# Will this change to a Trainium2 kernel pass its check?

The kernel runs 4 model parts in a row (falcon, t5enc, olmo, t5dec) on the 8 cores of one Trainium2 chip. It is written with Tile and Bass and kept as a source tree under src/, which a build step joins into one file. The check builds it, runs it in the instruction-level simulator with the race detector on, and compares the outputs with a reference. The source before the change passes.

## The change

~~~diff
--- a/src/common/psum.py
+++ b/src/common/psum.py
@@ -11,7 +11,8 @@
 def columns_of_row(nc, out, row, one, **how):
     n = row.shape[1]
     for k in range(n):
-        accumulate(nc, out[:, k : k + 1], [(row[:, k, :], one)], start=k == 0, stop=k == n - 1, **how)
+        last = accumulate(nc, out[:, k : k + 1], [(row[:, k, :], one)], start=k == 0, stop=k == n - 1, **how)
+    return last
 def transposes(nc, out, blocks, ident):
     for n, block in enumerate(blocks):
         last = nc.tensor.transpose(out[:, n, :], block, ident)
--- a/src/falcon/plan.py
+++ b/src/falcon/plan.py
@@ -12,7 +12,7 @@
     h_in=108,
     w_o=32,
     mix_in=48,
-    h2=64,
+    h2=64, ga_ba_raw=64,
     x2=80,
     mix_src=88,
     x=0, xn=8, h=16, w_qkv=124, v=148, ka=153, qa=161, pt=169, mix=181, junk=182,
--- a/src/falcon/project.py
+++ b/src/falcon/project.py
@@ -26,7 +26,7 @@
         src = cut_in(x[:], P)
         if chunks < KD:
             src = src[:, :, bass.ds((k.rank_on(nc.vector) % (KD // chunks)) * chunks, chunks)]
-        nc.vector.tensor_scalar(xn[:], src, mv[:, 0:1], rs[:], ALU.subtract, ALU.mult)
+        return nc.vector.tensor_scalar(xn[:], src, mv[:, 0:1], rs[:], ALU.subtract, ALU.mult)
     cost = 0.75 if chunks == KD else 0.07 + chunks * P / 2000.0
     return xn, k.op(f"norm{tag}", {"dve": (cost, norm)}, [ready], prio, scope=scope)
 def plan_turn(k, tag, xn, normed, dst, gains, prio, ways):
--- a/src/falcon/start.py
+++ b/src/falcon/start.py
@@ -2,11 +2,12 @@
 from concourse import bass
 from src.common.base import ACTF, ALU, F32, P, cut_in, flat
 from src.common.constants import causal
-from src.common.norms import in_runs, on_all
+from src.common.norms import on_all
+from src.common.ordering import follow
 from src.common.planner import Later, mm_us
-from src.common.psum import accumulate, affine, idle
+from src.common.psum import accumulate, affine, columns_of_row, idle
 from src.common.stream import Load
-from src.falcon.config import HC, KD, T
+from src.falcon.config import D, HC, KD, T
 def plan_start(k):
     nc, op = k.nc, k.op
     k.ident = k.const.ident
@@ -17,14 +18,24 @@
     )
     k.ready_ident = op("ident", {"pool": (0.7, k.const.make_first)}, prio=0)
     k.ready_pid_act = op("pid_act", {"act": (2.3, lambda: k.rank_on(nc.scalar))}, prio=-1)
-    op("warm_up", {"pe": (7.0, lambda: warm_up(18))}, [k.ready_ident], prio=-1)
+    op("warm_up", {"pe": (5.8, lambda: warm_up(15))}, [k.ready_ident], prio=-1)
     pid = op("pid_dve", {"dve": (2.0, lambda: k.rank_on(nc.vector))}, prio=-1)
-    raw = k.tile("ga_ba_raw", [P, 2, KD])
+    raw = k.tile("ga_ba_raw", [1, 2, D])
     ab = k.tile("ga_ba", [P, 2, KD], F32)
+    one = k.tile("one", [1, 1])
+    turned = Later(lambda: k.psum("pv", (P, 2 * KD), name="ga_ba_t"))
     def rows():
-        return [Load(raw[:, i, :], in_runs(k.ins[name][:]), [raw[:]]) for i, name in enumerate(("g_a", "b_a"))]
-    loaded = k.load("ga_ba", 0.1, rows, prio=0.12)
-    c = op("ga_ba", {"dve": (0.1, lambda: nc.vector.tensor_copy(ab[:], raw[:]))}, [loaded], 0.1)
+        nc.gpsimd.memset(one[:], 1.0)
+        return [Load(raw[:, i, :], k.ins[name][:].unsqueeze(0), [raw[:]]) for i, name in enumerate(("g_a", "b_a"))]
+    def turn():
+        out = turned.open()
+        for i in range(2):
+            row = raw[:, i, :].rearrange("o (p k) -> o k p", k=KD)
+            last = columns_of_row(nc, out[:, KD * i : KD * i + KD], row, one[:])
+        return last
+    loaded = k.load("ga_ba", 0.01, rows, prio=0.05)
+    t = op("turn_ga_ba", {"pe": (2.1, turn)}, [loaded], 0.1, opens="pv")
+    c = op("ga_ba", {"dve": (0.15, lambda: nc.vector.tensor_copy(flat(ab[:]), turned[:]))}, [t], 0.1, closes=[t])
     k.put_vectors(("g_a", "b_a"), flat(ab[:]), KD, c)
     for tag, n in (("q", 4), ("h", 8)):
         own = k.tile("ga_ba_" + tag, [P, 2, n], F32)
@@ -37,13 +48,17 @@
     nc, op = k.nc, k.op
     k.ka = k.tile("ka", [P, 2, 2, T])
     k.qa = k.tile("qa", [P, 2, 2, T])
-    def zero_ka(n):
-        return lambda: nc.gpsimd.memset(k.ka[:, n // 4, n // 2 % 2, n % 2 * T // 2 : (n % 2 + 1) * T // 2], 0.0)
+    def zero_ka(n, behind):
+        def emit():
+            inst = nc.gpsimd.memset(k.ka[:, n // 4, n // 2 % 2, n % 2 * T // 2 : (n % 2 + 1) * T // 2], 0.0)
+            for one in behind:
+                follow(k.tc, inst.ins, one.last.ins, "the port of SBUF")
+        return emit
     def zero_qa(pair):
         src = k.ident[:].unsqueeze(1).broadcast_to((P, 2 * T // P, P))
         dst = k.qa[:, pair, :, :].rearrange("p e (a b) -> p (e a) b", b=P)
         return lambda: nc.scalar.activation(dst, src, ACTF.Copy, scale=0.0)
-    piece = lambda n, deps: op(f"zero_ka{n}", {"pool": (0.46, zero_ka(n))}, [k.ready_ident, *deps], prio=0.7)
+    piece = lambda n, deps: op(f"zero_ka{n}", {"pool": (0.46, zero_ka(n, deps))}, [k.ready_ident, *deps], prio=0.7)
     k.zeroed = [piece(n, []) for n in range(4)]
     k.zeroed += [op(f"zero_qa{n}", {"act": (1.9, zero_qa(n))}, [k.ready_ident], prio=0.1) for n in range(2)]
     k.zero_rest = lambda after: k.zeroed.extend(piece(n, [after]) for n in range(4, 8))
--- a/src/falcon/tokens.py
+++ b/src/falcon/tokens.py
@@ -53,7 +53,7 @@
         return k.turned
     at = normalize(0, (("s0", "dve"), ("s1", "act")))
     pace = k.stats[0][1]
-    load_local(1, 1, 0.2, pace)
+    load_local(1, 1, 0.37, pace)
     for n in (1, 2):
         plan_loads_qkv(k, n, pace)
     k.keep_warm("warm_k", 2, [k.turned], 19.9)
@@ -61,7 +61,7 @@
     k.load_vectors(("b_k", "b_q", "b_v"), "s1", k.ready_ident, at[KD - 1], 0.5, 0.9)
     turned = normalize_share("q", 4, k.h_mid, 0.6, at[0], 11.0)
     plan_alibi(k, after=turned)
-    project(0, at, after=k.keep_warm("warm_q", 4, [turned], 0.6))
+    project(0, at)
     at = normalize(1, (("pv", "dve"), ("pv", "act")), after=turned)
     project(1, at)
     normalize_share("h", 8, k.h_in, 2.5, at[0], 15.0)
~~~

## Review

The diff moves ga_ba_raw to a one-partition row of 2 by D at offset 64 in src/falcon/plan.py, turns it on the PE into a pv tile, and adds follow edges to zero_ka. Which offsets, sizes and neighbours does src/falcon/plan.py give around 64 before the change?

~~~text
$ cat -n src/falcon/plan.py | sed -n '1,80p'
1	from src.common.arena import places
2	from src.common.base import F32, KB, P, flat
3	from src.common.exchange import Block
4	from src.common.handover import Rows
5	from src.common.plan import TOP
6	from src.falcon.config import D, DC, KD, NS
7	HEAP = (189, 201.875)
8	SPAN = (0, TOP)
9	PLACES = places(dict(
10	    w_up0=92, w_up1=108,
11	    x_late=92,
12	    h_in=108,
13	    w_o=32,
14	    mix_in=48,
15	    h2=64,
16	    x2=80,
17	    mix_src=88,
18	    x=0, xn=8, h=16, w_qkv=124, v=148, ka=153, qa=161, pt=169, mix=181, junk=182,
19	    w_up2=0, w_up3=16, w_down1=124, w_down2=140, recv=156, part=168, rest=181,
20	))
21	BANKS = dict(acc=(0, 1), s0=(2,), s1=(3,), st=(4,), pv=(6, 7))
22	SLOTS = range(NS)
23	ATTENTION = Block(
24	    ["q", "h", *(f"{kind}{s}" for kind in ("mix", "st", "h2_") for s in SLOTS)], groups=["q", "h", "late", "h2"]
25	)
26	def down_order(s):
27	    if s < NS - 1:
28	        return [(i, 0, DC) for i in (1, 2, 3, 0)]
29	    others = lambda lo, n: [(i, lo, n) for i in (1, 2, 3)]
30	    own = [(0, lo, P) for lo in range(0, DC, P)]
31	    return [*others(0, 256), own[0], *others(256, 128), *others(384, 128), *own[1:]]
32	def down_tags(s):
33	    return "acc s0 acc s1".split() if s < NS - 1 else "acc s0 acc s1 acc s0 acc pv pv s0 acc s1 acc".split()
34	DOWN = Block(
35	    [f"part{s}_{i}_{lo}" if i else f"rows{s}.{lo}" for s in SLOTS for i, lo, _ in down_order(s)],
36	    groups=["parts", "rows"],
37	)
38	def attention_landings(k):
39	    k.h_mid = k.tile("h_mid", [P, 8, KD // 4 * P], at="h", plus=8 * KB)
40	    k.h_in = k.tile("h_in", [P, 8, KD // 2 * P])
41	    k.mix_in = k.several("mix_in", NS, [P, 8, 2, P])
42	    k.h2 = k.several("h2", NS, [P, 4, 4, P])
43	    k.st2 = k.several("st2", NS, [P, 4, 6], F32)
44	    return [t[:] for t in (k.h_mid, k.h_in, *k.mix_in, *k.h2, *k.st2)]
45	def down_landings(k):
46	    k.landed = k.several("rows", NS, [P, 8, DC], at="w_o")
47	    k.own_rows = [*k.several("own_rows", NS - 1, [P, DC], at="mix_src"), k.landed[NS - 1][:, 0, :]]
48	    k.rows = Rows([flat(t[:]) for t in k.landed[: NS - 1]], 2, D)
49	    k.recv = k.several("recv", NS, [P, 3, DC])
50	    return [t[:] for t in (*k.recv, *k.landed)]
~~~

The plan places ga_ba_raw and h2 both at 64, with h2 listed at lines 38 to 44 as a landing tile of the attention exchange. Hazards named so far: remote h2 writes against the row reads, mistimed zero_ka edges. The offsets in src/falcon/plan.py need the sizes of h2 and the landing tiles. Which lines of src/ define tile placement, follow and landing registration?

~~~text
$ grep -rnE 'columns_of_row|def follow|in_runs|attention_landings|def places|def several|def tile|class .*Arena|ga_ba|zero_rest|zeroed|^(D|KD|NS|T|HC|DC)\b|def accumulate|def on_all' src
src/main.py:16:def tile_stack_falcon_t5_olmo_t5dec_kernel(tc, ins, outs):
src/common/arena.py:27:class Arena:
src/common/arena.py:58:    def tile(self, name, shape, dtype=BF16, at=None, plus=0, bufs=1):
src/common/arena.py:64:    def several(self, name, n, shape, dtype=BF16, at=None):
src/common/arena.py:98:def places(kib):
src/common/psum.py:2:def accumulate(nc, out, pairs, start=True, stop=True, each=None, **how):
src/common/psum.py:11:def columns_of_row(nc, out, row, one, **how):
src/common/norms.py:2:from src.common.psum import accumulate, affine, columns_of_row
src/common/norms.py:27:def in_runs(vector):
src/common/norms.py:29:def on_all(vector, n):
src/common/norms.py:32:    columns_of_row(nc, ps, row, one)
src/common/ordering.py:3:def follow(tc, inst, earlier, reason):
src/t5dec/config.py:3:T = 128
src/t5dec/config.py:4:D = 2048
src/t5dec/config.py:11:KD = D // P
src/olmo/config.py:3:T = 256
src/olmo/config.py:5:D = 2048
src/olmo/tiles.py:38:def tiles(s, x):
src/falcon/tokens.py:60:    k.zero_rest(k.x_done[0])
src/falcon/config.py:2:T, D, FF = 1024, 2048, 8192
src/falcon/config.py:5:KD = D // P
src/falcon/config.py:6:NS = 4
src/falcon/config.py:7:HC = 4
src/falcon/config.py:9:DC = D // 4
src/falcon/start.py:5:from src.common.norms import in_runs, on_all
src/falcon/start.py:22:    raw = k.tile("ga_ba_raw", [P, 2, KD])
src/falcon/start.py:23:    ab = k.tile("ga_ba", [P, 2, KD], F32)
src/falcon/start.py:25:        return [Load(raw[:, i, :], in_runs(k.ins[name][:]), [raw[:]]) for i, name in enumerate(("g_a", "b_a"))]
src/falcon/start.py:26:    loaded = k.load("ga_ba", 0.1, rows, prio=0.12)
src/falcon/start.py:27:    c = op("ga_ba", {"dve": (0.1, lambda: nc.vector.tensor_copy(ab[:], raw[:]))}, [loaded], 0.1)
src/falcon/start.py:30:        own = k.tile("ga_ba_" + tag, [P, 2, n], F32)
src/falcon/start.py:47:    k.zeroed = [piece(n, []) for n in range(4)]
src/falcon/start.py:48:    k.zeroed += [op(f"zero_qa{n}", {"act": (1.9, zero_qa(n))}, [k.ready_ident], prio=0.1) for n in range(2)]
src/falcon/start.py:49:    k.zero_rest = lambda after: k.zeroed.extend(piece(n, [after]) for n in range(4, 8))
src/falcon/start.py:88:    kr = op("key_rows", {"pool": (2.4, key_rows)}, [*k.zeroed, after], prio=2, lag=3.0)
src/falcon/start.py:93:    fi = [op(f"fill_qa{p}{e}", {"dve": (0.5, fill(p, e))}, [cc, *k.zeroed], prio=3) for p in range(2) for e in range(2)]
src/falcon/project.py:98:        return k.op(name, ways, [*deps, k.ready_vec[bias], *k.zeroed], 9, closes=closes, scope=scope)
src/falcon/plan.py:38:def attention_landings(k):
src/falcon/kernel.py:9:from src.falcon.plan import ATTENTION, BANKS, DOWN, HEAP, PLACES, SPAN, attention_landings, down_landings
src/falcon/kernel.py:21:    k.ex.open(ATTENTION, attention_landings(k))
(45 lines in all)
~~~

The grep gave D as 2048 and NS as 4; h2 starts at 64 and the raw row lies at the same place; h2 takes steps of 4 times 4 times 128 times 2, that is 4096 bytes, so the raw row of 2 times 2048 times 2 bytes lies over h2_0 and h2_1. In which order does src/falcon/kernel.py allocate these two?

~~~text
$ cat -n src/falcon/kernel.py | sed -n '1,70p'
1	from src.common.arena import in_bytes
2	from src.common.base import P
3	from src.common.planner import PlannedLayer
4	from src.common.sections import Relay
5	from src.falcon.attention import plan_attention, plan_exchange_mix
6	from src.falcon.config import NB, NS
7	from src.falcon.mlp import plan_down, plan_load_w_down, plan_load_w_up, plan_up
8	from src.falcon.oproj_ln2 import plan_ln2, plan_loads_o, plan_o_proj
9	from src.falcon.plan import ATTENTION, BANKS, DOWN, HEAP, PLACES, SPAN, attention_landings, down_landings
10	from src.falcon.start import plan_start, plan_zero_scores
11	from src.falcon.tokens import plan_ln1_qkv
12	def make(program):
13	    k = PlannedLayer(program, "falcon", 0, PLACES, BANKS)
14	    k.space.take(*in_bytes(SPAN))
15	    k.space.heap(*in_bytes(HEAP))
16	    k.space.take_banks()
17	    return k
18	def attend_and_up(k):
19	    k.w_up, k.ready_up, k.w_down, k.ready_down = {}, {}, {}, {}
20	    k.hid, k.hid_ready, k.up_read = {}, {}, {}
21	    k.ex.open(ATTENTION, attention_landings(k))
22	    plan_start(k)
23	    plan_zero_scores(k)
24	    plan_ln1_qkv(k)
25	    plan_loads_o(k)
26	    k.junk = [(t, None) for t in k.several("junk", 2, [P, 512])]
27	    mix_src = k.several("mix_src", NS, [P, 2, 2, P])
28	    mixed = [plan_attention(k, j, mix_src[j // 2]) for j in range(NB)]
29	    sent = [plan_exchange_mix(k, s, mix_src[s], mixed[2 * s : 2 * s + 2]) for s in range(NS)]
30	    stats = [plan_o_proj(k, s, sent[s]) for s in range(NS)]
31	    k.h2_in = [plan_ln2(k, s, stats[s]) for s in range(NS)]
32	    qkv = lambda b: [k.k_done[b], k.q_done[b], k.v_done[b], k.v_done[b + 1]]
33	    plan_load_w_up(k, 0, k.x_read, 1.3, pace=k.k_done[4])
34	    plan_load_w_up(k, 2, [*k.x2_ready, k.x_done[1]], 1.4, pace=k.k_done[4])
35	    plan_load_w_up(k, 3, qkv(0) + qkv(2), 1.5, pace=k.k_done[4])
36	    plan_load_w_up(k, 1, qkv(4) + qkv(6), 1.6)
37	    for s in range(NS):
38	        after = [k.last_exp]
39	        if s:
40	            after.append(k.settle(f"settle_h2_{s - 1}", "h2", k.h2_in[s - 1], 8.0, 8.5))
41	        plan_up(k, s, [k.h2_in[s], k.o_done[2]], after)
42	    plan_load_w_down(k, 1, qkv(6), 1.7, pace=k.hid_ready[1][1])
43	    plan_load_w_down(k, 2, mixed, 1.8)
44	    plan_load_w_down(k, 3, k.up_read[3][0:1], 1.9)
45	    plan_load_w_down(k, 0, k.up_read[3][1:2], 2.0)
46	    k.plan.run()
47	    k.ex.close()
48	def down(k, early):
49	    k.ex.open(DOWN, down_landings(k))
50	    k.relay = Relay(k.tc, "down", ("summed", "copied"))
51	    for s in range(NS):
52	        plan_down(k, s)
53	    k.early(early, 70)
54	    k.plan.run()
55	    k.ex.close()
~~~

Line 21 of src/falcon/kernel.py opens the exchange on h2 before line 22 allocates ga_ba_raw over the same bytes. What does src/common/exchange.py do with the landing tiles at open?

~~~text
$ cat -n src/common/exchange.py | sed -n '1,80p'
1	from contextlib import ExitStack
2	from concourse import bass
3	from src.common.base import CORES, ENG, WHOLE_CHIP
4	from src.common.ordering import note_own_send, skip_own_sends, skip_triggers
5	from src.common.routes import address, arms
6	BY_RANK = dict(repeat="R p f -> S p R f")
7	ROWS = dict(repeat="R p f -> S (R p) f")
8	SPREAD = dict(repeat="R (i j) f -> S (R i) (j f)", sizes={"i": 16, "j": 8})
9	class Block:
10	    def __init__(self, sets, groups=(), like=()):
11	        self.sets, self.groups, self.like = list(sets), list(groups), dict(like)
12	        assert len(set(self.sets)) == len(self.sets) and set(self.like) <= set(self.sets)
13	        self.slots = len(self.sets) - len(self.like) + len(self.groups)
14	class Set:
15	    def __init__(self, slot):
16	        self.slot, self.triggers = slot, []
17	        self.forget()
18	    def expect(self, count, into, ranks=range(CORES)):
19	        for rank in ranks:
20	            self.owed[rank] += count
21	            self.into[rank].append(into)
22	    def forget(self):
23	        self.owed, self.into = dict.fromkeys(range(CORES), 0), {r: [] for r in range(CORES)}
24	class Group:
25	    def __init__(self, slot):
26	        self.slot, self.due, self.sources = slot, dict.fromkeys(range(CORES), 0), {r: [] for r in range(CORES)}
27	    def note(self, rank, source, count):
28	        self.due[rank] += count
29	        self.sources[rank].append(source)
30	class Exchange:
31	    def __init__(self, tc):
32	        self.tc, self.nc, self.cc, self._open = tc, tc.nc, None, None
33	    def open(self, block, landings):
34	        assert self._open is None, "the block before is still open"
35	        self._open, landings = ExitStack(), list(landings)
36	        self.cc = self._open.enter_context(
37	            self.tc.collective(replica_groups=WHOLE_CHIP, sems=block.slots, shared_outs=landings)
38	        )
39	        free, self._sets = iter(self.cc.sems), {}
40	        for name in block.sets:
41	            shared = name in block.like
42	            self._sets[name] = Set(self._sets[block.like[name]].slot if shared else next(free))
43	        self._groups = {name: Group(next(free)) for name in block.groups}
44	    def close(self):
45	        for name in self._groups:
46	            self.settle(name)
47	        owing = [name for name, one in self._sets.items() if any(one.owed.values())]
48	        assert not owing, f"nobody awaits {owing}"
49	        self._open.close()
50	        self._open = None
51	    def broadcast(self, name, dst, src, *, group=None, **pattern):
52	        one, group = self._sets[name], group and self._groups[group]
53	        one.expect(self.cc.remote_dma_broadcast_einops(
54	            dst, src, remote_sem=one.slot, local_sem=group.slot if group else None, **pattern
55	        ), dst)
56	        one.triggers.append(self.cc.last_trigger.ins)
57	        note_own_send(self.tc, self.cc.last_trigger.ins)
58	        if group:
59	            for rank in range(CORES):
60	                group.note(rank, src, self.nc.gpsimd.remote_dma_broadcast_local_sem_inc)
61	    def arrive(self, name, into=None, hold=False):
62	        one = self._sets[name]
63	        owed, landed = set(one.owed.values()), one.into[0]
64	        assert len(owed) == 1, f"{name} brings the cores different counts: {one.owed}"
65	        one.forget()
66	        return self.cc.wait_inc(one.slot, *owed, acquire=landed if into is None else into, block_collective=hold)
67	    def arrive_on(self, rank, *names):
68	        for one in (self._sets[name] for name in names):
69	            self.cc.wait_inc(one.slot, one.owed[rank], acquire=one.into[rank])
70	    def forget(self, *names):
71	        for name in names:
72	            self._sets[name].forget()
73	    def gather(self, name, dst, src, **how):
74	        self.broadcast(name, dst, src, **how)
75	        return self.arrive(name)
76	    def skip_own(self, name, inst):
77	        skip_triggers(self.tc, inst.ins, self._sets[name].triggers)
78	    def send(self, name, moves, *, group=None, then=None, apart=False):
79	        group, plans = group and self._groups[group], {rank: moves(rank) for rank in range(CORES)}
80	        set_of = lambda rank: self._sets[name(rank) if callable(name) else name]
~~~

src/common/exchange.py line 37 hands the landings to tc.collective as shared_outs, and arrive calls wait_inc with an acquire on the landing. Which lines of the library define collective and shared_outs?

~~~text
$ grep -rnE 'shared_outs|def collective' lib/concourse
(library or docs, not printed)
~~~

The grep pointed to lib/concourse/tile.py line 2266 for the definition of collective, and line 692 for the record that keeps shared_outs. Which lines of the docs speak of a tile placed at an explicit offset over another live tile?

~~~text
$ grep -rnE 'offset=|overlap|explicit offset|displace|same bytes|reuse' docs
(library or docs, not printed)
~~~

The docs grep pointed to docs/trainium-docs/programming-models/02-tile.md line 48, where tiles placed with offset= may overlap, and the first write of one is held back until all use of previously written tiles on those bytes is over. What exactly does that section promise for overlapping tiles and their order?

~~~text
$ cat -n docs/trainium-docs/programming-models/02-tile.md | sed -n '26,85p'
(library or docs, not printed)
~~~

By line 48 the first write of a tile comes after all use of previously written tiles on those bytes; by line 62 an instruction whose input tile and output tile share bytes makes the compile end in a deadlock. Whether opening the collective counts as a write of h2_0 therefore decides; what does the code behind collective in lib/concourse/tile.py do with shared_outs?

~~~text
$ cat -n lib/concourse/tile.py | sed -n '2342,2421p'
(library or docs, not printed)
~~~

By the docstring the shared APs go with the first of the barrier's steps, except on HBM pairs; line 37 of src/common/exchange.py passes WHOLE_CHIP, so h2_0 and h2_1 are likely claimed at the open, ahead of the raw row's load: hazard one, a slot cycle. Do the docs say what a tile named in shared_outs does to another tile that shares its bytes?

~~~text
$ grep -rnE 'shared_outs|entry barrier.*tile|landing.*(tile|bytes)' docs
(library or docs, not printed)
~~~

docs/trainium-docs/programming-models/02-tile.md line 87, in the section on pool reuse waits, counts other cores' writes into a tile among the users that Tile does not see, and has the signal that allows them list the tile, in its release= or in tc.collective(shared_outs=...); that the open then claims h2_0 is likely, not stated there. The planner decides in which program order the raw row's load comes; does src/common/planner.py fix a schedule and give last on an operation?

~~~text
$ cat -n src/common/planner.py | sed -n '1,80p'
1	from contextlib import nullcontext
2	from src.common.arena import Turns
3	from src.common.base import BF16, F32, P
4	from src.common.layer import Layer
5	from src.common.norms import as_rows
6	from src.common.psum import accumulate, affine
7	def mm_us(n, count=1):
8	    return count * max(n / 1950.0 + 0.0005, 0.026)
9	def act_us(n, scaled=False):
10	    return (0.27 if scaled else 0.18) + n / 1200.0
11	def dve_us(n, rate=1):
12	    return 0.07 + n / (960.0 * rate)
13	SEM_US = 0.12
14	class Op:
15	    __slots__ = ("name", "ways", "deps", "prio", "opens", "closes", "lag", "end", "seq", "engine", "last", "scope")
16	    def __init__(self, name, ways, deps, prio, opens, closes, lag, seq, scope):
17	        self.name, self.ways, self.prio, self.lag, self.scope = name, ways, prio, lag, scope
18	        self.opens = (opens,) if isinstance(opens, str) else opens or ()
19	        self.closes = [c if isinstance(c, tuple) else (c, c.opens[0]) for c in closes]
20	        self.deps = [d for d in deps if d is not None]
21	        self.seq, self.end, self.engine, self.last = seq, None, None, None
22	class Planner:
23	    def __init__(self, nc, banks):
24	        self.nc, self.ops, self.clock = nc, [], {}
25	        self.slots = {tag: [0.0] * n for tag, n in banks.items()}
26	        self.turn = {tag: 0 for tag in banks}
27	        self.log = []
28	    def op(self, name, ways, deps=(), prio=0, opens=None, closes=(), lag=SEM_US, scope=None):
29	        one = Op(name, ways, deps, prio, opens, list(closes), lag, len(self.ops), scope)
30	        self.ops.append(one)
31	        return one
32	    def _start(self, o, eng):
33	        ready = 0.0
34	        for d in o.deps:
35	            ready = max(ready, d.end + (d.lag if d.engine != eng else 0.0))
36	        for tag in o.opens:
37	            slot = self.slots[tag][self.turn[tag]]
38	            if slot is None:
39	                return None
40	            ready = max(ready, slot)
41	        return max(ready, self.clock.get(eng, 0.0))
42	    def _pick(self, avail):
43	        first, able = {}, {}
44	        for o in avail:
45	            found = [(s + cost, s, eng) for eng, (cost, _) in o.ways.items() if (s := self._start(o, eng)) is not None]
46	            if found:
47	                _, start, eng = min(found)
48	                able.setdefault(eng, []).append((start, o))
49	                first[eng] = min(first.get(eng, start), start)
50	        assert able, "planner: every available op waits for a PSUM bank, such as " + avail[0].name
51	        eng = min(first, key=first.get)
52	        start, o = min(
53	            ((start, o) for start, o in able[eng] if start <= first[eng] + 0.02), key=lambda so: (so[1].prio, so[1].seq)
54	        )
55	        return o, eng, start
56	    def run(self):
57	        waits, users, avail, held = {}, {}, [], {}
58	        for o in self.ops:
59	            pending = [d for d in o.deps if d.end is None]
60	            for d in pending:
61	                users.setdefault(d, []).append(o)
62	            if pending:
63	                waits[o] = len(pending)
64	            else:
65	                avail.append(o)
66	        self.ops = []
67	        while avail:
68	            o, eng, start = self._pick(avail)
69	            avail.remove(o)
70	            for tag in o.opens:
71	                turn = self.turn[tag]
72	                held[o, tag], self.slots[tag][turn] = turn, None
73	                self.turn[tag] = (turn + 1) % len(self.slots[tag])
74	            cost, emit = o.ways[eng]
75	            o.engine, o.end = eng, start + cost
76	            self.clock[eng] = o.end
77	            self.log.append((start, o.end, eng, o.name))
78	            with self.nc.named_scope(o.scope) if o.scope else nullcontext():
79	                o.last = emit()
80	            for opener, tag in o.closes:
~~~

The planner calls emit in planned order inside run (line 79), and last takes the emitted value, so norm's new return feeds follow; line 21 of src/falcon/kernel.py opens the exchange before that run. Does src/ fix the program order for Tile's scheduler?

~~~text
$ grep -rnE 'manual_schedule|tile_pool|sbuf_pool|psum_pool|TileContext|priority|reuse_waits|falcon\.(make|attend)|attend_and_up|\.ex\.open|in_order' src
src/main.py:17:    with tc.sbuf_pool(name="arena", bufs=1) as sbuf, tc.psum_pool(name="banks", bufs=1) as psum, tc.manual_schedule():
src/main.py:20:    a = falcon.make(program)
src/main.py:21:    falcon.attend_and_up(a)
src/t5dec/kernel.py:61:    st.ex.open(SETS, [*(t[:] for t in landings), before.out_all])
src/olmo/kernel.py:26:    s.ex.open(sets(tail.sets), landings(s, tail.landings))
src/falcon/kernel.py:18:def attend_and_up(k):
src/falcon/kernel.py:21:    k.ex.open(ATTENTION, attention_landings(k))
src/falcon/kernel.py:49:    k.ex.open(DOWN, down_landings(k))
src/t5enc/kernel.py:38:    e.ex.open(SETS, landings(e))
~~~

src/main.py line 17 opens tc.manual_schedule, and the falcon open is emitted before the planned run. Which lines of src/falcon read, write or send into h2 and x2 after the start, to close the cycle?

~~~text
$ grep -rnE '\bh2\b|k\.x2|"x2"|x2_ready|h2_in|in_runs|"late"' src/falcon
src/falcon/start.py:5:from src.common.norms import in_runs, on_all
src/falcon/start.py:25:        return [Load(raw[:, i, :], in_runs(k.ins[name][:]), [raw[:]]) for i, name in enumerate(("g_a", "b_a"))]
src/falcon/mlp.py:29:        hid = k.tile(f"hid{s}", [P, KF, P], at="h2", plus=(s - 1) * 4 * KB)
src/falcon/mlp.py:35:            return lambda: [(w(d), k.h2[s][:, d // 4, d % 4, :]) for d in range(KD)]
src/falcon/mlp.py:50:    add_bias = lambda: nc.vector.tensor_tensor(rest[:], k.x2[s][:], k.b_down[:], ALU.add)
src/falcon/plan.py:15:    h2=64,
src/falcon/plan.py:24:    ["q", "h", *(f"{kind}{s}" for kind in ("mix", "st", "h2_") for s in SLOTS)], groups=["q", "h", "late", "h2"]
src/falcon/plan.py:42:    k.h2 = k.several("h2", NS, [P, 4, 4, P])
src/falcon/plan.py:44:    return [t[:] for t in (k.h_mid, k.h_in, *k.mix_in, *k.h2, *k.st2)]
src/falcon/attention.py:124:        k.ex.send(f"mix{s}", moves, group="late")
src/falcon/oproj_ln2.py:11:    nc, k.x2, k.x2_ready, k.o_done = k.nc, [], [], {}
src/falcon/oproj_ln2.py:27:        x2 = k.tile(f"x2_{s}", [P, DC], F32, at="x2", plus=s * 2 * KB)
src/falcon/oproj_ln2.py:34:        k.x2.append(x2)
src/falcon/oproj_ln2.py:35:        k.x2_ready.append(k.op(f"x2_{s}", {"dve": (0.6, add)}, [ld, bias, k.k_done[2]], 9))
src/falcon/oproj_ln2.py:44:    add = lambda: nc.vector.tensor_tensor(k.x2[s][:], acc[:], k.x2[s][:], ALU.add)
src/falcon/oproj_ln2.py:45:    stats = lambda: nc.vector.bn_stats(k.st2[s][:, 0, :], k.x2[s][:])
src/falcon/oproj_ln2.py:46:    a = k.op(f"{tag}.add", {"dve": (0.7, add)}, [k.o_done[s], k.x2_ready[s]], 8, closes=[first], scope=tag)
src/falcon/oproj_ln2.py:48:    send = lambda: share_in_die(k.ex, f"st{s}", k.st2[s], NEAR_ENGINES, "late")
src/falcon/oproj_ln2.py:58:        nc.vector.tensor_scalar(xn[:], k.x2[s][:], mv[:, 0:1], rs[:], ALU.subtract, ALU.mult)
src/falcon/oproj_ln2.py:64:            affine(nc, "act", k.h2[s][:, 0, i, :], tp[:, i, :], k.column("g_m", i), k.column("b_m", i))
src/falcon/oproj_ln2.py:68:    send = lambda: share_in_die(k.ex, f"h2_{s}", k.h2[s], ALL_ENGINES, "h2")
src/falcon/kernel.py:31:    k.h2_in = [plan_ln2(k, s, stats[s]) for s in range(NS)]
src/falcon/kernel.py:34:    plan_load_w_up(k, 2, [*k.x2_ready, k.x_done[1]], 1.4, pace=k.k_done[4])
src/falcon/kernel.py:40:            after.append(k.settle(f"settle_h2_{s - 1}", "h2", k.h2_in[s - 1], 8.0, 8.5))
src/falcon/kernel.py:41:        plan_up(k, s, [k.h2_in[s], k.o_done[2]], after)
~~~

Lines 64 and 68 of src/falcon/oproj_ln2.py write and send h2, which follow the projections, and src/falcon/mlp.py line 35 reads h2, so h2_0 ends far behind the turned row. The slot cycle on 64 KB weighs most; the start flag in the shared pv bank and the scheduler's compiled slot code stay unread. Does the check stop on a wait cycle?

## Verdict

1. The change replaces the [P, 2, KD] ga_ba_raw, which had no entry in PLACES, by a [1, 2, D] row at 64 KB (2 x 2048 x 2 = 8192 bytes, 64 to 72 KB). In src/falcon/plan.py, h2 starts there in steps of 4 x 4 x 128 x 2 = 4096 bytes, so the row covers h2_0 and h2_1.
2. src/falcon/kernel.py line 21 opens the exchange with h2 among the shared_outs (src/common/exchange.py line 37), before plan_start and plan.run. By the docstring in lib/concourse/tile.py the shared APs go with the first of the barrier's steps, except on HBM pairs, so the open likely claims h2_0 and h2_1.
3. The raw load follows in plan.run. By 02-tile.md line 48 its first write is held back until all use of previously written tiles on those bytes is over; these are h2_0 and h2_1 if the open counts as a write of them, which is likely.
4. Those last uses (oproj_ln2.py lines 64 and 68, mlp.py line 35) come after LN1, which needs ga_ba, which needs the turned row: a cycle.
5. zero_ka's follow points at x_done emitted earlier by planner dependency, with norm now returning its instruction; likely closed. hid at h2 (mlp.py line 29) and x2 at 80 KB do not reach the row early.
6. Open: start in the second columns_of_row run of one pv bank, the dropped warm_q order, and the compiled slot rule. The cycle weighs most.

Forecast: deadlock.

## The check

~~~text
tile_stack_falcon_t5_olmo_t5dec.py: 49 modules, 3458 lines
E   concourse.bass_interp.DeadlockException: Deadlock detected!
E   Tile ga_ba_raw_124 (needed by I-25815, InstRemoteWaitInc from src/common/stream.py:27) is waiting for a slot of tag 'offset=65536 bytes=8192 bufs=1 align_bytes=32' of pool 'arena' (bufs=1); live tiles on the bytes of that tag's free slots: h20_113, h21_114.
E   If tiles on the same bytes must be live at the same time, give one of them other bytes, for example with offset= or a larger ring window.
Core 0 deadlocked waiting for tile slot ga_ba_raw_124 (space=SB, bytes=1048576, tag=Some("offset=65536 bytes=8192 bufs=1 align_bytes=32_arena_95")) in I-25815
(cores stuck: [0]; every core's waits and its program are in check.log)
1 failed
~~~

## Finding the cause

The check did stop at the build: ga_ba_raw waits for the slot that h20 and h21 hold at offset 65536. A place for 8192 bytes with no landing tile is sought, and x2 at 80 KB is a candidate. When are the x2 tiles first written in src/falcon/oproj_ln2.py, and behind which operations?

~~~text
$ cat -n src/falcon/oproj_ln2.py | sed -n '8,50p'
8	from src.falcon.config import DC, FC, NS
9	from src.falcon.project import plan_rstd
10	def plan_loads_o(k):
11	    nc, k.x2, k.x2_ready, k.o_done = k.nc, [], [], {}
12	    k.w_o = k.several("w_o", 8, [P, 2, DC])
13	    place = lambda: (k.rank_on(nc.sync) // 4, k.rank_on(nc.sync) % 4)
14	    def load_w_o(i):
15	        def loads():
16	            g, _ = place()
17	            gi = g * -1 + 1 if i & 4 else g
18	            row = (gi * 4 + k.in_die(nc.sync, i & 3)) * FC
19	            return [Load(k.w_o[i][:], k.ins["w_o"][bass.ds(row, FC), :].rearrange("(f p) n -> p f n", p=P))]
20	        return loads
21	    k.ready_w_o = [k.load(f"w_o{i}", 0.25, load_w_o(i), prio=1.2, pace=k.k_done[4]) for i in range(8)]
22	    b_o, k.b_down = k.tile("b_o", [P, DC], at="x", plus=4 * KB), k.tile("b_down", [P, DC])
23	    biases = lambda: [Load(t[:], on_all(k.ins[n][:], DC)) for t, n in ((b_o, "b_o"), (k.b_down, "b_down"))]
24	    bias = k.load("biases", 0.25, biases, [k.x_done[1]], prio=1.1)
25	    for s in range(NS):
26	        xs = k.tile(f"xs{s}", [P, DC], at="x", plus=s * KB)
27	        x2 = k.tile(f"x2_{s}", [P, DC], F32, at="x2", plus=s * 2 * KB)
28	        def load(s=s, xs=xs):
29	            g, c = place()
30	            return [Load(xs[:], k.ins["x"][bass.ds((g + 2 * s) * P, P), bass.ds(c * DC, DC)])]
31	        def add(xs=xs, x2=x2):
32	            nc.vector.tensor_tensor(x2[:], xs[:], b_o[:], ALU.add)
33	        ld = k.load(f"xs{s}", 0.13, load, [k.x_done[0]], prio=1.1)
34	        k.x2.append(x2)
35	        k.x2_ready.append(k.op(f"x2_{s}", {"dve": (0.6, add)}, [ld, bias, k.k_done[2]], 9))
36	def plan_o_proj(k, s, arrived):
37	    nc, tag = k.nc, f"o{s}"
38	    where = "acc" if s < NS - 1 else "s0"
39	    acc = Later(lambda: k.psum(where, (P, DC), name="o"))
40	    pairs = lambda i: lambda: [(k.mix_in[s][:, i, f, :], k.w_o[i][:, f, :]) for f in range(2)]
41	    prio = 27 if s == 0 else 30 + s
42	    pieces = [(lambda t: t[:], pairs(i), [arrived, k.ready_w_o[i]], i == 0, i == 7, prio) for i in range(8)]
43	    first, k.o_done[s] = k.sum_in_pieces(tag, acc, where, tag, pieces, mm_us(DC, 2))
44	    add = lambda: nc.vector.tensor_tensor(k.x2[s][:], acc[:], k.x2[s][:], ALU.add)
45	    stats = lambda: nc.vector.bn_stats(k.st2[s][:, 0, :], k.x2[s][:])
46	    a = k.op(f"{tag}.add", {"dve": (0.7, add)}, [k.o_done[s], k.x2_ready[s]], 8, closes=[first], scope=tag)
47	    b = k.op(f"{tag}.stats", {"dve": (0.6, stats)}, [a], 8, scope=tag)
48	    send = lambda: share_in_die(k.ex, f"st{s}", k.st2[s], NEAR_ENGINES, "late")
49	    return k.send(f"send_st{s}", send, [b], 7, (8.0, 12.0, 13.0, 11.0)[s])
50	def plan_ln2(k, s, arrived):
~~~

Line 32 of src/falcon/oproj_ln2.py writes x2 first on the DVE, in the op of line 35 behind k_done[2] and so after the LayerNorm gains; the x2 tiles of 4 times 2 KB end at 88 KB. Which tiles of src/falcon are placed with at= or plus=, and could any other of them reach 80 to 88 KB?

~~~text
$ grep -rnE 'at=|plus=|k\.several\(|_heap|space\.(take|drop)|end_heap' src/falcon
src/falcon/tokens.py:13:        x[b] = k.tile(f"x{b}", [P, D], at="x", plus=b * 4 * KB)
src/falcon/tokens.py:21:        x[tag] = k.tile(f"x{tag}", [P, D], at="x_late", plus=plus)
src/falcon/tokens.py:31:    h0 = k.tile("h0", [P, 2, KD, P], at="h")
src/falcon/tokens.py:46:        own = k.tile("own_" + tag, [P, n, P], at="x_late", plus={"q": 8, "h": 10}[tag] * KB)
src/falcon/start.py:70:    k.m_cols = k.several("m_cols", 2, [P, 2, P])
src/falcon/mlp.py:11:    w = k.w_up[q] = k.several(f"w_up{q}", 4, [P, 4, 512])
src/falcon/mlp.py:18:    w = k.w_down[i] = k.several(f"w_down{i}", 4, [P, 4, DC], at=("w_up1", "w_down1", "w_down2", "w_up0")[i])
src/falcon/mlp.py:29:        hid = k.tile(f"hid{s}", [P, KF, P], at="h2", plus=(s - 1) * 4 * KB)
src/falcon/mlp.py:49:    rest = k.tile(f"rest{s}", [P, DC], F32, at="rest", plus=s * 2 * KB)
src/falcon/mlp.py:75:    part = k.tile(f"part{s}_{i}_{lo}", [P, width], at="part", plus=((3 * s + i - 1) * DC + lo) * 2)
src/falcon/project.py:18:    xn = k.tile(f"xn_{tag}", [P, P, chunks], at=key, plus=plus)
src/falcon/project.py:59:            w = k.tile(f"{name}_sb{part}", [P, size, FC], at="w_qkv", plus=(8 * n + 4 * part) * KB)
src/falcon/plan.py:39:    k.h_mid = k.tile("h_mid", [P, 8, KD // 4 * P], at="h", plus=8 * KB)
src/falcon/plan.py:41:    k.mix_in = k.several("mix_in", NS, [P, 8, 2, P])
src/falcon/plan.py:42:    k.h2 = k.several("h2", NS, [P, 4, 4, P])
src/falcon/plan.py:43:    k.st2 = k.several("st2", NS, [P, 4, 6], F32)
src/falcon/plan.py:46:    k.landed = k.several("rows", NS, [P, 8, DC], at="w_o")
src/falcon/plan.py:47:    k.own_rows = [*k.several("own_rows", NS - 1, [P, DC], at="mix_src"), k.landed[NS - 1][:, 0, :]]
src/falcon/plan.py:49:    k.recv = k.several("recv", NS, [P, 3, DC])
src/falcon/oproj_ln2.py:12:    k.w_o = k.several("w_o", 8, [P, 2, DC])
src/falcon/oproj_ln2.py:22:    b_o, k.b_down = k.tile("b_o", [P, DC], at="x", plus=4 * KB), k.tile("b_down", [P, DC])
src/falcon/oproj_ln2.py:26:        xs = k.tile(f"xs{s}", [P, DC], at="x", plus=s * KB)
src/falcon/oproj_ln2.py:27:        x2 = k.tile(f"x2_{s}", [P, DC], F32, at="x2", plus=s * 2 * KB)
src/falcon/kernel.py:14:    k.space.take(*in_bytes(SPAN))
src/falcon/kernel.py:16:    k.space.take_banks()
src/falcon/kernel.py:26:    k.junk = [(t, None) for t in k.several("junk", 2, [P, 512])]
src/falcon/kernel.py:27:    mix_src = k.several("mix_src", NS, [P, 2, 2, P])
~~~

The list shows x2 itself at 80, hid from 64 in steps of 4 KB, and xn of src/falcon/project.py line 18 under a key and plus not yet seen. Can xn reach 80 KB?

~~~text
$ cat -n src/falcon/project.py | sed -n '10,62p'
10	    a = k.op(name + "_ve", {"dve": (0.1, lambda: affine(nc, "dve", ve[:], mv[:, 1:2], bias=EPS))}, [after], prio)
11	    power = lambda: rsqrt_on_pool(nc, out[:], ve[:], k.const.minus_half[:, 0:1])
12	    return out, k.op(name, {"pool": (0.6, power)}, [a, k.ready_ident], prio)
13	def plan_ln1_block(k, tag, x, loaded, prio, chunks=KD, after=None):
14	    nc, scope = k.nc, f"ln1_{tag}"
15	    st = k.tile("ln1_st", [P, 4, 6], F32, bufs=2)
16	    mv = k.tile("ln1_mv", [P, 2], F32, bufs=2)
17	    key, plus = {0: ("xn", 0), 1: ("xn", 4 * KB), "q": ("x_late", 12 * KB), "h": ("x_late", 14 * KB)}[tag]
18	    xn = k.tile(f"xn_{tag}", [P, P, chunks], at=key, plus=plus)
19	    def stats(i):
20	        return lambda: nc.vector.bn_stats(st[:, i, :], x[:, i * 512 : (i + 1) * 512])
21	    done = [k.op(f"stats{tag}.{i}", {"dve": (0.6, stats(i))}, [loaded[i], after], prio, scope=scope) for i in range(4)]
22	    k.stats[tag] = done
23	    ag = k.op(f"aggr{tag}", {"dve": (0.27, lambda: nc.vector.bn_aggr(mv[:], st[:]))}, done, prio, scope=scope)
24	    rs, ready = plan_rstd(k, f"rs{tag}", mv, ag, prio)
25	    def norm():
26	        src = cut_in(x[:], P)
27	        if chunks < KD:
28	            src = src[:, :, bass.ds((k.rank_on(nc.vector) % (KD // chunks)) * chunks, chunks)]
29	        return nc.vector.tensor_scalar(xn[:], src, mv[:, 0:1], rs[:], ALU.subtract, ALU.mult)
30	    cost = 0.75 if chunks == KD else 0.07 + chunks * P / 2000.0
31	    return xn, k.op(f"norm{tag}", {"dve": (cost, norm)}, [ready], prio, scope=scope)
32	def plan_turn(k, tag, xn, normed, dst, gains, prio, ways):
33	    nc, out, chunks, scope = k.nc, {}, xn.shape[-1], f"ln1_{tag}"
34	    per = min(8, chunks)
35	    for n, (bank, engine) in enumerate(ways):
36	        lo = n * per
37	        tile = Later(lambda bank=bank: k.psum(bank, (P, per, P), BF16, name="ln1_t"))
38	        def pe(lo=lo, tile=tile):
39	            transposes(nc, tile.open(), [xn[:, :, lo + i] for i in range(per)], k.ident[:])
40	        def empty(first, lo=lo, tile=tile, engine=engine):
41	            for d in range(first, first + per // 2):
42	                affine(nc, engine, dst(d), tile[:, d - lo, :], k.column(gains[0], d), k.column(gains[1], d))
43	        cost = {"pe": (mm_us(P, per), pe)}
44	        t = k.op(f"turn{tag}.{lo}", cost, [normed, k.ready_ident], prio, opens=bank, scope=scope)
45	        k.turned, prev, us = t, None, {"act": act_us(P, True), "dve": 0.27}[engine]
46	        for first in (lo, lo + per // 2):
47	            prev = k.op(
48	                f"evac{tag}.{first}", {engine: (per // 2 * us, lambda empty=empty, first=first: empty(first))},
49	                [t, k.ready_vec[gains[0]], prev], prio, closes=[t] if first > lo else (), scope=scope,
50	            )
51	            for d in range(first, first + per // 2):
52	                out[d] = prev
53	    return out
54	def plan_loads_qkv(k, n, pace=None):
55	    nc = k.nc
56	    for name, prio, parts in ((("w_k", 0.15, 2), ("w_q", 0.35, 1), ("w_v", 0.4, 1))[n],):
57	        size, loads = KD // parts, []
58	        for part in range(parts):
59	            w = k.tile(f"{name}_sb{part}", [P, size, FC], at="w_qkv", plus=(8 * n + 4 * part) * KB)
60	            src = k.ins[name][:, :].rearrange("(p k) f -> p k f", p=P)[:, part * size : (part + 1) * size, :]
61	            load = lambda w=w, src=src: [Load(w[:], src)]
62	            loads.append((w, k.load(f"{name}{part}", 1.0 / parts, load, prio=prio, pace=pace)))
~~~

What does columns_of_row's older caller in src/common/norms.py do with the row and the bank, and which shape has in_runs, so that the row's turn can be compared?

~~~text
$ cat -n src/common/norms.py | sed -n '1,36p'
1	from src.common.base import ACTF, ALU, P
2	from src.common.psum import accumulate, affine, columns_of_row
3	def rsqrt_on_pool(nc, out, mean, minus_half):
4	    return nc.gpsimd.tensor_tensor(out, mean, minus_half, ALU.pow)
5	def mean_plus_eps(engine, out, sums, n, eps):
6	    return engine.tensor_scalar(out, sums, 1.0 / n, eps, ALU.mult, ALU.add)
7	def inv_rms(nc, engine, out, sums, n, eps, minus_half, mean=None):
8	    mean = out if mean is None else mean
9	    mean_plus_eps(engine, mean, sums, n, eps)
10	    return rsqrt_on_pool(nc, out, mean, minus_half)
11	def rsqrt_on_act(nc, out, sums, n, eps):
12	    nc.scalar.activation(out, sums, ACTF.Ln, scale=1.0 / n, bias=eps)
13	    nc.scalar.activation(out, out, ACTF.Exp, scale=-0.5)
14	def square_sum(nc, junk, values, out):
15	    return nc.scalar.activation(out=junk, in_=values, func=ACTF.Square, accum_out=out)
16	def split_in_two(engine, out, column):
17	    engine.tensor_copy(out[:, 0:1], column)
18	    engine.tensor_tensor(out[:, 1:2], column, out[:, 0:1], ALU.subtract)
19	def sum_over_cores(nc, out, rows, pick, **how):
20	    return accumulate(nc, out, [(rows, pick)], **how)
21	def rows_of(nc, column, out, rowf):
22	    nc.vector.transpose(rowf[:], column[:])
23	    for q in range(4):
24	        nc.gpsimd.partition_broadcast(out[:, 32 * q : 32 * q + 32], rowf[32 * q : 32 * q + 1, :], channels=P)
25	def as_rows(vector):
26	    return vector.rearrange("(n p) -> n p", p=P)
27	def in_runs(vector):
28	    return vector.rearrange("(p n) -> p n", p=P)
29	def on_all(vector, n):
30	    return vector.unsqueeze(0).broadcast_to((P, n))
31	def turn_row(nc, ps, row, one, out):
32	    columns_of_row(nc, ps, row, one)
33	    return affine(nc, "dve", out, ps[:])
34	def row_on_all(nc, ps, row, ones, out):
35	    accumulate(nc, ps, [(ones, row)])
36	    return affine(nc, "act", out, ps)
~~~

Which lines of docs/trainium-docs tell what start does to the bank at a matmul, and whether a second accumulation run in the bank disturbs columns that the first one has finished?

~~~text
$ grep -rnE 'start=True|start_flag|pending.zero|zero region|accumulation group|accumulate flag' docs/trainium-docs
(library or docs, not printed)
~~~

The docs say that start clears the has_written bits of the bank on the quadrants written, not the data, and that the matmul then overwrites its own output elements, so the two finished runs in the pv bank likely stand; xn lies at 8, 12, 104 and 106 KB in lines read, away from 80. Does the kernel pass once the raw row moves from the landing bytes to the x2 bytes?

The message says that ga_ba_raw waits for the slot at offset 65536, 8192 bytes, while h20 and h21 live on those bytes. The plan line h2=64, ga_ba_raw=64 of the change set this off. src/falcon/kernel.py line 21 opens the exchange with h2 among the landings before plan.run; the entry signal, emitted there with h2 as release, likely takes the bytes of h2_0 and h2_1. The load section of src/common/stream.py line 27 comes later and must wait for the last use of h2_0 and h2_1, which src/falcon/mlp.py line 35 reads. Those reads need LN1, whose gains need that very load. x2 is no landing and is first written at src/falcon/oproj_ln2.py line 32, behind k_done.

~~~diff
--- a/src/falcon/plan.py
+++ b/src/falcon/plan.py
@@ -12,8 +12,8 @@
     h_in=108,
     w_o=32,
     mix_in=48,
-    h2=64, ga_ba_raw=64,
-    x2=80,
+    h2=64,
+    x2=80, ga_ba_raw=80,
     mix_src=88,
     x=0, xn=8, h=16, w_qkv=124, v=148, ka=153, qa=161, pt=169, mix=181, junk=182,
     w_up2=0, w_up3=16, w_down1=124, w_down2=140, recv=156, part=168, rest=181,
~~~

The row then fills 80 to 88 KB, exactly the four x2 tiles of 2 KB, and is read by the turn before the first x2 write, which waits for k_done. The build likely finds an order, and the outputs likely match the reference without a race.

~~~text
tile_stack_falcon_t5_olmo_t5dec.py: 49 modules, 3458 lines
Relative error of output 0 in the simulator: 4.741e-03
Relative error of output 1 in the simulator: 6.382e-03
Relative error of output 2 in the simulator: 7.222e-03
Relative error of output 3 in the simulator: 8.189e-03
1 passed
~~~

## Why

The change put ga_ba_raw at 64 KB in src/falcon/plan.py, on the bytes of h2_0 and h2_1. src/falcon/kernel.py line 21 opens the exchange with h2 among its landings before plan.run emits the row's load. The build stopped: an instruction from src/common/stream.py line 27 waited for the row's slot while h20 and h21 were live. The reads of h2 in src/falcon/mlp.py come behind LN1, whose gains come from that row, so the wait closed a cycle. Moving only ga_ba_raw to 80 KB, on the bytes of x2, made the check pass, which bears this out. The runs do not isolate which instruction claimed h2; the entry signal is likely.

In these runs the row's load failed on bytes held by landing tiles whose last use depended on it, and held on the bytes of x2, whose own first write comes behind k_done[2].

Read before the verdict: src/falcon/plan.py:1-80, src/falcon/kernel.py:1-70, src/common/exchange.py:1-80, docs/trainium-docs/programming-models/02-tile.md:26-85, lib/concourse/tile.py:2342-2421, src/common/planner.py:1-80.
